# Will this change to a Trainium2 kernel pass its check?

The kernel runs 3 model parts in a row (tinystar, lstm, stablelm) on the 8 cores of one Trainium2 chip. It is written with Tile and Bass and kept as a source tree under src/, which a build step joins into one file. The check builds it, runs it in the instruction-level simulator with the race detector on, and compares the outputs with a reference. The source before the change passes.

## The change

~~~diff
--- a/src/duet.py
+++ b/src/duet.py
@@ -3,7 +3,6 @@
 from src.common.types import Act
 from src.common.warm import warm
 from src.lstm import cell, project, start, steps
-from src.lstm.config import EARLY
 from src.stablelm import attend, heads, load, output
 class Duet:
     def __init__(self, lanes, arena, c, ls, sl, keys, stream, exchange, ins, vectors):
@@ -22,7 +21,6 @@
     def drive(self, i, quarters, step=(0, 1)):
         return lambda s: cell.drive(s, self.arena, self.c, self.ls, i, quarters, step)
     def second_drive(self, s):
-        s.pe.wait(s.dve, s.dve.n)
         self.drive(0, range(4), (1,))(s)
     def columns(self, s):
         load.columns(s, self.arena, self.c, self.sl, 4)
@@ -31,13 +29,8 @@
             warm(s, self.arena, 5, self.c.ident[:], self.ls.w_back[:, 0, :], n)
             s.done(s.pe, self.c.ident)
         return piece
-    def by_step(self, n):
-        return lambda s: s.give(("inputs", n // 2, n % 2), s.dve, cell.by_step(s, s.dve, self.ls, n // 2, n % 2))
-    def own_inputs(self, i):
-        def piece(s):
-            s.sp.wait(s.dve, s.dve.n)
-            project.own_columns(s, self.c, self.ls, i, self.own)
-        return piece
+    def own_inputs(self, s):
+        project.own_columns(s, self.c, self.ls, s.dve)
     def product(self, i):
         return lambda s: project.product(s, self.arena, self.c, self.ls, i, 7)
     def turned_rows(self, i):
@@ -58,8 +51,6 @@
         return lambda s: self.decode.scores(s, g)
     def rows(self, *groups):
         return lambda s: self.decode.rows(s, *groups)
-    def exp(self, s):
-        self.c.table(s, Act.Exp)
     def weigh(self, g):
         return lambda s: self.decode.weigh(s, g)
     def spread(self, g):
@@ -67,34 +58,31 @@
     def pieces(self):
         low, high = (0, 1), (2, 3)
         return (
-            (self.second_drive, self.by_step(2), self.by_step(3), self.own_inputs(0), self.late(3), self.drive(1, low), self.turn(2)),
-            (self.drive(1, high), self.by_step(4), self.by_step(5), self.own_inputs(1), self.columns, self.late(3), self.drive(2, low)),
-            (self.product(0), self.drive(2, (2,)), self.first_rows, self.by_step(6), self.late(3), self.drive(2, (3,)),
+            (self.second_drive, self.late(3), self.drive(1, low), self.turn(2)),
+            (self.drive(1, high), self.own_inputs, self.columns, self.late(3), self.drive(2, low)),
+            (self.product(0), self.drive(2, (2,)), self.first_rows, self.late(3), self.drive(2, (3,)),
              self.turned_rows(0), self.turn(2), self.warm(4)),
-            (self.statistics, self.late(3), self.own_inputs(2), self.drive(3, range(4), (0,))),
-            (self.by_step(7), self.own_inputs(3), self.late(1), self.own_columns, self.qkv(0), self.drive(3, range(4), (1,)),
-             self.turn(2)),
+            (self.statistics, self.late(3), self.drive(3, range(4), (0,))),
+            (self.late(1), self.own_columns, self.qkv(0), self.drive(3, range(4), (1,)), self.turn(2)),
             (self.turn(2), self.late(4), self.qkv(1), self.turn(1), self.rotate, self.turn(1), self.warm(4)),
             (self.product(1), self.queries, self.decode.prepare, self.late(2), self.turn(4), self.scores(0), self.turned_rows(1),
              self.scores(1), self.rows(0)),
-            (self.late(4), self.product(2), self.rows(1), self.exp, self.scores(2), self.weigh(0), self.weigh(1),
+            (self.late(4), self.product(2), self.rows(1), self.scores(2), self.weigh(0), self.weigh(1),
              self.turned_rows(2), self.scores(3), self.rows(2, 3), self.spread(0), self.spread(1)),
         )
     def sends(self):
         ls, sl, gather = self.ls, self.sl, self.exchange.gather
-        inputs = lambda n: lambda: start.send_inputs(ls, self.exchange, n)
         rows = lambda i: lambda: self.outputs.rows(self.exchange, ls, i)
         tokens, store = lambda: self.outputs.tokens(self.exchange, ls), self.outputs
-        return ((inputs(4), inputs(5)), (tokens, inputs(6)), (lambda: gather(sl.x[:], ls.first[:]), inputs(7), store.store_tokens), (), (rows(0),), (),
+        return ((), (tokens,), (lambda: gather(sl.x[:], ls.first[:]), store.store_tokens), (), (rows(0),), (),
                 (rows(1), lambda: store.store_rows(0)), (rows(2),))
     def run(self, outputs):
         self.outputs = outputs
         lanes, arena, c, ls, sl = self.lanes, self.arena, self.c, self.ls, self.sl
-        for n in range(EARLY):
-            start.send_inputs(ls, self.exchange, n, hold=n == 1)
+        start.send_inputs(ls, self.exchange)
         with Section(lanes, "start_state") as s:
             start.start_state(s, arena, c, ls)
-            c.table(s, Act.Sigmoid)
+            c.table(s, Act.Exp)
             load.small(s, self.ins, sl, self.vectors)
             s.sp.wait(s.act, s.act.n)
             self.stream.pump(s, 2)
--- a/src/lstm/cell.py
+++ b/src/lstm/cell.py
@@ -1,4 +1,3 @@
-from src.common import moves
 from src.common.types import P, Act, Alu
 from src.lstm.config import CELL, FORGET, FT, IN, KT, OUT, SEQS
 def gate(arena, i, t, q, n=1):
@@ -8,25 +7,19 @@
     both = p.w_in[:, 0:2, :]
     s.dve.mark(s.lanes.nc.vector.tensor_tensor(both, both, p.w_in[:, FT:KT, :], Alu.add))
     s.hand(s.dve, p.w_in)
-def by_step(s, lane, p, i, t):
-    src = p.xt[2 * i + t]
-    view = src[:].rearrange("p r (f b) -> p f b r", f=FT)
-    n = moves.copy(s, lane, p.xs[i][:, t].rearrange("p f (b r) -> p f b r", r=8), view)
-    s.done(lane, p.xs[i], src)
-    return n
 def drive(s, arena, c, p, i, quarters, steps=(0, 1)):
     nc = s.lanes.nc
-    s.claim(s.pe, *(("inputs", i, t) for t in steps), ("gates", i % 2))
+    s.claim(s.pe, ("gates", i % 2))
     opens = lambda q, t: i > 0 and (q == IN if len(steps) == 2 else t == 0 and q in (IN, OUT))
     for q in quarters:
         for t in steps:
             out = gate(arena, i, t, q)
             for k in range(FT):
-                nc.tensor.matmul(out, lhsT=p.w_in[:, k, q * P:(q + 1) * P], rhs=p.xs[i][:, t, k, :], start=opens(q, t) and k == 0, stop=False,
+                nc.tensor.matmul(out, lhsT=p.w_in[:, k, q * P:(q + 1) * P], rhs=p.inputs(2 * i + t, k), start=opens(q, t) and k == 0, stop=False,
                                  skip_group_check=True)
             last = nc.tensor.matmul(out, lhsT=p.b_in[:, q * P:(q + 1) * P], rhs=c.ones[:, 0:SEQS], start=False, stop=False, skip_group_check=True)
     s.pe.mark(last)
-    s.done(s.pe, p.w_in, p.b_in, p.xs[i], c.ones, arena.pairs[i % 2])
+    s.done(s.pe, p.w_in, p.b_in, *(p.xt[min(2 * i + t, 1)] for t in steps), c.ones, arena.pairs[i % 2])
 def back(s, arena, p, i, t, state):
     nc, counts = s.lanes.nc, []
     for q in range(4):
@@ -43,22 +36,27 @@
     old, new = p.cell[t], p.cell[1 - t]
     flat = p.gate[:].rearrange("p q b -> p (q b)")
     s.act.wait(s.pe, most)
-    sig = s.act.mark(nc.scalar.activation(flat[:, 0:CELL * SEQS], gate(arena, i, t, IN, 2), Act.Sigmoid))
+    half = s.act.mark(nc.scalar.activation(flat[:, 0:CELL * SEQS], gate(arena, i, t, IN, 2), Act.Tanh, scale=0.5))
     tan = s.act.mark(nc.scalar.activation(p.gate[:, CELL, :], gate(arena, i, t, CELL), Act.Tanh))
-    s.dve.wait(s.act, sig)
-    s.dve.mark(nc.vector.tensor_tensor(p.prod[:, 1, :], p.gate[:, FORGET, :], old[:], Alu.mult))
+    s.dve.wait(s.act, half)
+    s.dve.mark(nc.vector.scalar_tensor_tensor(p.prod[:, 1, :], p.gate[:, FORGET, :], 1.0, old[:], Alu.add, Alu.mult))
     s.dve.wait(s.act, tan)
-    s.dve.mark(nc.vector.tensor_tensor(p.prod[:, 0, :], p.gate[:, IN, :], p.gate[:, CELL, :], Alu.mult))
+    s.dve.mark(nc.vector.scalar_tensor_tensor(p.prod[:, 0, :], p.gate[:, IN, :], 1.0, p.gate[:, CELL, :], Alu.add, Alu.mult))
     s.dve.wait_self()
-    n = s.dve.mark(nc.vector.tensor_tensor(new[:], p.prod[:, 0, :], p.prod[:, 1, :], Alu.add))
+    n = s.dve.mark(nc.vector.tensor_tensor(p.prod[:, 1, :], p.prod[:, 0, :], p.prod[:, 1, :], Alu.add))
     s.act.wait(s.pe, ready)
-    out = s.act.mark(nc.scalar.activation(p.gate[:, OUT, :], gate(arena, i, t, OUT), Act.Sigmoid))
+    out = s.act.mark(nc.scalar.activation(p.gate[:, OUT, :], gate(arena, i, t, OUT), Act.Tanh, scale=0.5))
     s.give(("gates", i % 2), s.act, out)
     s.done(s.act, arena.pairs[i % 2])
     s.act.wait(s.dve, n)
-    n = s.act.mark(nc.scalar.activation(p.prod[:, 0, :], new[:], Act.Tanh))
+    n = s.act.mark(nc.scalar.activation(p.prod[:, 0, :], p.prod[:, 1, :], Act.Tanh, scale=0.5))
+    s.dve.wait_self()
+    s.dve.mark(nc.vector.tensor_scalar(new[:], p.prod[:, 1, :], 0.5, None, Alu.mult))
+    s.dve.wait(s.act, out)
+    s.dve.mark(nc.vector.tensor_scalar(p.gate[:, OUT, :], p.gate[:, OUT, :], 0.5, 0.5, Alu.mult, Alu.add))
     s.dve.wait(s.act, n)
-    s.hand(s.act, p.gate, p.prod, new)
+    s.dve.wait_self()
+    s.hand(s.act, p.gate, p.prod)
     s.dve.mark(nc.vector.tensor_tensor(p.send[t][:], p.gate[:, OUT, :], p.prod[:, 0, :], Alu.mult))
     s.hand(s.dve, p.send[t])
     s.hand(s.dve, p.gate, p.prod, *p.cell, skip=1)
--- a/src/lstm/config.py
+++ b/src/lstm/config.py
@@ -3,5 +3,5 @@
 FT = 6
 FIRST_I, PER = 32, 12
 IN, FORGET, CELL, OUT = range(4)
-EARLY = 4
+AHEAD = (1, STEPS - 1)
 
--- a/src/lstm/plan.py
+++ b/src/lstm/plan.py
@@ -1,14 +1,18 @@
 from src.common.types import BF16, F32, P
-from src.lstm.config import FT, HID, KT, PER, SEQS, STEPS
+from src.lstm.config import AHEAD, FT, HID, KT, PER, SEQS, STEPS
 class Plan:
+    def inputs(self, n, k):
+        src = self.xt[0] if n == 0 else self.xt[1]
+        return src[:].rearrange("p r (n f b) -> p n f r b", f=FT, b=PER)[:, max(n - 1, 0), k]
     def __init__(self, arena):
         early = arena.region("act", skip=3072)
-        self.xt = [early.take(f"ls_xt{n}", [P, 8, FT * PER], BF16) for n in range(STEPS)]
+        self.xt = [early.take(f"ls_xt{i}", [P, 8, n * FT * PER], BF16) for i, n in enumerate(AHEAD)]
         act = arena.region("act", skip=12 * 1024)
         self.state = [act.take(f"ls_state{i}", [P, 2, KT, SEQS], BF16) for i in range(4)]
+        h0t = act.at
         self.h0t = act.take("ls_h0t", [P, KT, SEQS], BF16)
-        self.xs = [act.take(f"ls_xs{i}", [P, 2, FT, SEQS], BF16) for i in range(4)]
-        self.xown = act.take("ls_xown", [P, STEPS, SEQS], BF16)
+        self.xown = arena.place("ls_xown", [P, STEPS, SEQS], BF16, h0t)
+        act = arena.region("act", skip=36 * 1024)
         self.send = [act.take(f"ls_send{i}", [P, SEQS], BF16) for i in range(2)]
         self.cell = [act.take(f"ls_cell{i}", [P, SEQS], F32) for i in range(2)]
         self.gate = act.take("ls_gate", [P, 4, SEQS], F32)
--- a/src/lstm/project.py
+++ b/src/lstm/project.py
@@ -1,10 +1,13 @@
 import concourse.bass as bass
 from src.common import moves
 from src.common.types import P, Alu
-from src.lstm.config import FT, KT, SEQS
-def own_columns(s, c, p, i, lane):
-    src = p.xs[i][:, :, bass.ds(c.pid % FT, 1), :].rearrange("p t f b -> p t (f b)")
-    s.load(lane, p.xown[:, 2 * i:2 * i + 2, :], src, p.xown, p.xs[i])
+from src.lstm.config import AHEAD, FT, KT, PER, SEQS
+def own_columns(s, c, p, lane):
+    for i, n in enumerate(AHEAD):
+        src = p.xt[i][:].rearrange("p r (n f b) -> p n f r b", f=FT, b=PER)[:, :, bass.ds(c.pid % FT, 1)]
+        out = p.xown[:, i:i + n, :].rearrange("p n (f r b) -> p n f r b", f=1, r=8)
+        lane.mark((s.lanes.nc.scalar.copy if lane is s.act else s.lanes.nc.vector.tensor_copy)(out, src))
+    s.done(lane, p.xown, *p.xt)
 def product(s, arena, c, p, i, bank):
     nc = s.lanes.nc
     ps = arena.bank(bank)[:, 0:2 * SEQS]
@@ -12,8 +15,11 @@
     for k in range(KT):
         last = nc.tensor.matmul(ps, lhsT=p.w_own[:, k, :], rhs=p.state[i][:, :, k, :], start=k == 0, stop=k == KT - 1)
     s.dve.wait(s.pe, s.pe.mark(last))
-    n = s.dve.mark(nc.vector.scalar_tensor_tensor(p.yt[:].rearrange("p t b -> p (t b)"), ps, p.b_own[:, 0:1],
-                                                  p.xown[:, 2 * i:2 * i + 2, :].rearrange("p t b -> p (t b)"), Alu.add, Alu.add))
+    by_core = lambda t: t.rearrange("p (r b) -> p r b", r=8)
+    for t in range(2):
+        out, x = p.yt[:, t, :].rearrange("p (b r) -> p r b", r=8), by_core(p.xown[:, 2 * i + t, :])
+        last = nc.vector.scalar_tensor_tensor(out, by_core(ps[:, t * SEQS:(t + 1) * SEQS]), p.b_own[:, 0:1], x, Alu.add, Alu.add)
+    n = s.dve.mark(last)
     s.give(bank, s.dve)
     s.give("yt", s.dve, n)
     s.done(s.pe, p.w_own, p.state[i], arena.pairs[bank // 2])
--- a/src/lstm/start.py
+++ b/src/lstm/start.py
@@ -1,7 +1,7 @@
 from src.common import moves
 from src.common.types import P
 from src.lstm import cell
-from src.lstm.config import FIRST_I, KT, PER, SEQS
+from src.lstm.config import AHEAD, FIRST_I, KT, PER, SEQS
 def turned(s, arena, c, p, ready):
     out = p.xsend[:].rearrange("p s f b -> p f s b")
     for h, (lane, first, n) in enumerate(((s.act, 0, 4), (s.dve, 4, 2))):
@@ -14,18 +14,23 @@
         s.done(lane, arena.pairs[3])
     s.done(s.dve, p.y0)
     s.done(s.pe, p.y0, c.ident, arena.pairs[3])
-def send_inputs(p, exchange, n, hold=False):
-    exchange.gather(p.xt[n][:], p.xsend[:, n].rearrange("p f b -> p (f b)"), hold=hold)
+def send_inputs(p, exchange):
+    first = 0
+    for xt, n in zip(p.xt, AHEAD):
+        exchange.gather(xt[:], p.xsend[:, first:first + n].rearrange("p n f b -> p (n f b)"))
+        first += n
 def start_state(s, arena, c, p):
     nc = s.lanes.nc
     ps = arena.bank16(4)
     n = moves.turn(s, c, ps, [p.h0[k // 4][:, k % 4 * P:(k % 4 + 1) * P] for k in range(KT)], slice(0, SEQS))
-    moves.copy_after(s, s.dve, p.h0t[:].rearrange("p k b -> p (k b)"), ps[:, 0:KT * SEQS], (s.pe, n))
+    by_core = lambda t: t.rearrange("p k (r b) -> p k r b", r=8)
+    natural = lambda t: t.rearrange("p (k b r) -> p k r b", r=8, b=PER)
+    moves.copy_after(s, s.dve, by_core(p.h0t[:]), natural(ps[:, 0:KT * SEQS]), (s.pe, n))
     s.hand(s.dve, p.h0t)
     ps = arena.bank16(5)
     nc.tensor.transpose(ps[:, 0:SEQS], p.c0[:], c.ident[0:SEQS, 0:SEQS])
     n = s.pe.mark(nc.tensor.transpose(ps[:, SEQS:SEQS + 1], p.b_row[:], c.ident[0:1, 0:1]))
-    moves.copy_after(s, s.act, p.cell[0][:], ps[:, 0:SEQS], (s.pe, n))
+    moves.copy_after(s, s.act, by_core(p.cell[0][:].unsqueeze(1)), natural(ps[:, 0:SEQS]), (s.pe, n))
     moves.copy(s, s.act, p.b_own[:], ps[:, SEQS:SEQS + 1])
     cell.fold(s, p)
     s.done(s.pe, *p.h0, p.c0, p.b_row, c.ident, arena.pairs[2])
--- a/src/lstm/steps.py
+++ b/src/lstm/steps.py
@@ -7,8 +7,6 @@
         if n == 0:
             state = p.h0t
             cell.back(s, arena, p, 0, 0, state)
-            ready, _ = (cell.by_step(s, s.dve, p, 0, k) for k in range(2))
-            s.pe.wait(s.dve, ready)
             cell.drive(s, arena, c, p, 0, (0, 1, 2), (0,))
             first = most = s.pe.n
             cell.drive(s, arena, c, p, 0, (3,), (0,))
--- a/src/schedule.py
+++ b/src/schedule.py
@@ -15,7 +15,7 @@
 from src.tinystar import layers as tinystar
 from src.tinystar import load as tinystar_load
 from src.tinystar.plan import Plan as TinystarPlan
-SENDS = 2 + 2 * 2 + STEPS + STEPS + 1 + 1 + STEPS // 2 + 2 + 2
+SENDS = 2 + 2 * 2 + 2 + STEPS + 1 + 1 + STEPS // 2 + 2 + 2
 DMAS = RING + 4
 def all_loads(ins, c, ts, ls, sl):
     first, second = tinystar_load.loads(ins, ts, 0), tinystar_load.loads(ins, ts, 1)
--- a/src/stablelm/plan.py
+++ b/src/stablelm/plan.py
@@ -28,11 +28,13 @@
         self.mv = early.take("sl_mv", [P, 2], F32)
         self.rstd = early.take("sl_rstd", [P, 1], F32)
         self.stat = early.take("sl_stat", [P, 8, GROUPS], F32)
-        early = arena.region("act", skip=3 * KB)
+        self.ht = arena.region("act", skip=26112).take("sl_ht", [P, KT, P], BF16)
+        early = arena.region("act", skip=26112 + 4 * KB)
         self.qkv = early.take("sl_qkv", [P, 3 * OWN], F32)
         self.rot = early.take("sl_rot", [P, 2, 8 * 2 * ROT], F32)
         self.qd = early.take("sl_qd", [P, OWN], BF16)
         self.qx = early.take("sl_qx", [P, 2, HEADS, BATCH], BF16)
+        assert early.at <= arena.region("act", skip=36 * KB).at
         late = arena.region("act", skip=8 * KB)
         self.y2all = [late.take(f"sl_y2all{i}", [P, 8, OWN], BF16) for i in range(2)]
         self.xn = arena.region("act", skip=43904).take("sl_xn", [P, HALF], BF16)
@@ -43,13 +45,12 @@
         self.px = [dead.take(f"sl_px{g}", [P, 2, 8, PER], BF16) for g in range(GROUPS)]
         self.conv = dead.take("sl_conv", [P, 2, P], F32)
         assert dead.at <= arena.region("const", skip=11 * KB).at
-        self.ht = arena.region("act", skip=26112).take("sl_ht", [P, KT, P], BF16)
         late = arena.region("act", skip=16 * KB)
         self.m1 = late.take("sl_m1", [P, HEADS, P], BF16)
         self.mix32 = late.take("sl_mix32", [P, OWN], F32)
         self.mixb = late.take("sl_mixb", [P, OWN], BF16)
         self.mixt = [late.take(f"sl_mixt{i}", [P, 2, P // 2], BF16) for i in range(2)]
         self.y2 = [late.take(f"sl_y2{i}", [P, OWN], BF16) for i in range(2)]
-        late = arena.region("act", skip=30 * KB)
+        late = arena.region("act", skip=3 * KB)
         self.mixall = [late.take(f"sl_mixall{i}", [P, 8, 2, P // 2], BF16) for i in range(2)]
 
~~~

## Review

The diff drops the wait of second_drive, the by_step copies, self.exp and the xs tiles, and places xown over h0t in the act region. This look at src/duet.py asks how pieces orders the drives, own_inputs and late around the steps, and which users of the Exp table remain there.

~~~text
$ cat -n src/duet.py | sed -n '1,80p'
1	from src.common import norm
2	from src.common.order import Section
3	from src.common.types import Act
4	from src.common.warm import warm
5	from src.lstm import cell, project, start, steps
6	from src.lstm.config import EARLY
7	from src.stablelm import attend, heads, load, output
8	class Duet:
9	    def __init__(self, lanes, arena, c, ls, sl, keys, stream, exchange, ins, vectors):
10	        self.lanes, self.arena, self.c, self.ls, self.sl, self.stream, self.exchange = lanes, arena, c, ls, sl, stream, exchange
11	        self.keys, self.decode = keys, attend.Decode(lanes.nc, arena, c, sl)
12	        self.own, self.vectors, self.ins = lanes.dma(), vectors, ins
13	    def turn(self, n):
14	        return lambda s: self.keys.turn(s, n)
15	    def pump(self, n):
16	        return lambda s: self.stream.pump(s, n)
17	    def late(self, n):
18	        def piece(s):
19	            s.sp.wait(s.dve, s.dve.n)
20	            self.stream.pump(s, n)
21	        return piece
22	    def drive(self, i, quarters, step=(0, 1)):
23	        return lambda s: cell.drive(s, self.arena, self.c, self.ls, i, quarters, step)
24	    def second_drive(self, s):
25	        s.pe.wait(s.dve, s.dve.n)
26	        self.drive(0, range(4), (1,))(s)
27	    def columns(self, s):
28	        load.columns(s, self.arena, self.c, self.sl, 4)
29	    def warm(self, n):
30	        def piece(s):
31	            warm(s, self.arena, 5, self.c.ident[:], self.ls.w_back[:, 0, :], n)
32	            s.done(s.pe, self.c.ident)
33	        return piece
34	    def by_step(self, n):
35	        return lambda s: s.give(("inputs", n // 2, n % 2), s.dve, cell.by_step(s, s.dve, self.ls, n // 2, n % 2))
36	    def own_inputs(self, i):
37	        def piece(s):
38	            s.sp.wait(s.dve, s.dve.n)
39	            project.own_columns(s, self.c, self.ls, i, self.own)
40	        return piece
41	    def product(self, i):
42	        return lambda s: project.product(s, self.arena, self.c, self.ls, i, 7)
43	    def turned_rows(self, i):
44	        return lambda s: project.turned(s, self.arena, self.c, self.ls, i, 7)
45	    def first_rows(self, s):
46	        project.first_rows(s, self.arena, self.c, self.ls, 6)
47	    def statistics(self, s):
48	        heads.statistics(s, self.sl)
49	    def own_columns(self, s):
50	        load.own_input(s, self.c, self.sl, self.own)
51	    def qkv(self, part):
52	        return lambda s: heads.project(s, self.arena, self.c, self.sl, part)
53	    def rotate(self, s):
54	        heads.rotate(s, self.sl)
55	    def queries(self, s):
56	        heads.spread(s, self.arena, self.c, self.sl, self.decode)
57	    def scores(self, g):
58	        return lambda s: self.decode.scores(s, g)
59	    def rows(self, *groups):
60	        return lambda s: self.decode.rows(s, *groups)
61	    def exp(self, s):
62	        self.c.table(s, Act.Exp)
63	    def weigh(self, g):
64	        return lambda s: self.decode.weigh(s, g)
65	    def spread(self, g):
66	        return lambda s: self.decode.spread(s, g)
67	    def pieces(self):
68	        low, high = (0, 1), (2, 3)
69	        return (
70	            (self.second_drive, self.by_step(2), self.by_step(3), self.own_inputs(0), self.late(3), self.drive(1, low), self.turn(2)),
71	            (self.drive(1, high), self.by_step(4), self.by_step(5), self.own_inputs(1), self.columns, self.late(3), self.drive(2, low)),
72	            (self.product(0), self.drive(2, (2,)), self.first_rows, self.by_step(6), self.late(3), self.drive(2, (3,)),
73	             self.turned_rows(0), self.turn(2), self.warm(4)),
74	            (self.statistics, self.late(3), self.own_inputs(2), self.drive(3, range(4), (0,))),
75	            (self.by_step(7), self.own_inputs(3), self.late(1), self.own_columns, self.qkv(0), self.drive(3, range(4), (1,)),
76	             self.turn(2)),
77	            (self.turn(2), self.late(4), self.qkv(1), self.turn(1), self.rotate, self.turn(1), self.warm(4)),
78	            (self.product(1), self.queries, self.decode.prepare, self.late(2), self.turn(4), self.scores(0), self.turned_rows(1),
79	             self.scores(1), self.rows(0)),
80	            (self.late(4), self.product(2), self.rows(1), self.exp, self.scores(2), self.weigh(0), self.weigh(1),
~~~

The diff of src/duet.py shows run calling start_state, but not the rest of run. This look asks for the remaining lines of run, to learn what follows start_state and how the step loop receives pieces and sends.

~~~text
$ cat -n src/duet.py | sed -n '80,140p'
80	            (self.late(4), self.product(2), self.rows(1), self.exp, self.scores(2), self.weigh(0), self.weigh(1),
81	             self.turned_rows(2), self.scores(3), self.rows(2, 3), self.spread(0), self.spread(1)),
82	        )
83	    def sends(self):
84	        ls, sl, gather = self.ls, self.sl, self.exchange.gather
85	        inputs = lambda n: lambda: start.send_inputs(ls, self.exchange, n)
86	        rows = lambda i: lambda: self.outputs.rows(self.exchange, ls, i)
87	        tokens, store = lambda: self.outputs.tokens(self.exchange, ls), self.outputs
88	        return ((inputs(4), inputs(5)), (tokens, inputs(6)), (lambda: gather(sl.x[:], ls.first[:]), inputs(7), store.store_tokens), (), (rows(0),), (),
89	                (rows(1), lambda: store.store_rows(0)), (rows(2),))
90	    def run(self, outputs):
91	        self.outputs = outputs
92	        lanes, arena, c, ls, sl = self.lanes, self.arena, self.c, self.ls, self.sl
93	        for n in range(EARLY):
94	            start.send_inputs(ls, self.exchange, n, hold=n == 1)
95	        with Section(lanes, "start_state") as s:
96	            start.start_state(s, arena, c, ls)
97	            c.table(s, Act.Sigmoid)
98	            load.small(s, self.ins, sl, self.vectors)
99	            s.sp.wait(s.act, s.act.n)
100	            self.stream.pump(s, 2)
101	            self.keys.turn(s, 4)
102	        for n, (pieces, sends) in enumerate(zip(self.pieces(), self.sends())):
103	            steps.run(lanes, arena, c, ls, n, self.exchange, pieces, sends)
104	            if n == 3:
105	                norm.power(lanes, c, sl, self.exchange.cc.last_trigger)
106	                with Section(lanes, "centre") as s:
107	                    heads.turned(s, arena, c, sl)
108	        self.mix()
109	        outputs.rows(self.exchange, ls, 3)
110	        for half in range(2):
111	            self.exchange.gather(sl.mixall[half][:].rearrange("p r u b -> p r (u b)"), sl.mixt[half][:].rearrange("p u b -> p (u b)"))
112	        for i in range(1, 4):
113	            outputs.store_rows(i)
114	        with Section(lanes, "warm") as s:
115	            warm(s, arena, 0, self.c.ident[:], sl.w[2][:, 0:2, :], 5)
116	            s.done(s.pe, sl.w[2], self.c.ident)
117	        for half in range(2):
118	            output.run(lanes, arena, sl, half)
119	            rows = slice(half * 64, half * 64 + 64)
120	            self.exchange.to_first(sl.y2all[half][rows], sl.y2[half][rows], lambda r: sl.y2all[half][rows, r, :])
121	        for half in range(2):
122	            outputs.store_last(sl.y2all[half], half)
123	    def mix(self):
124	        d = self.decode
125	        with Section(self.lanes, "mix") as s:
126	            self.stream.pump(s, len(self.stream.loads) - self.stream.sent)
127	            d.weigh(s, 2)
128	            d.weigh(s, 3)
129	            d.mix(s, 0)
130	            self.product(3)(s)
131	            d.new_weights(s, 0)
132	            d.mix(s, 1)
133	            self.turned_rows(3)(s)
134	            d.spread(s, 2)
135	            d.take(s, 0)
136	            d.take(s, 1)
137	            self.qkv(2)(s)
138	            d.finish(s, 0)
139	            d.spread(s, 3)
140	            d.mix(s, 2)
~~~

run puts start_state at lines 95-101, then one steps.run per step at 102-103; after the change own_inputs is in the second step and product(0) in the third. From the import at line 2, this look asks what Section, give, claim, done and hand in src/common/order.py really order: tiles, engines or counts.

~~~text
$ cat -n src/common/order.py | sed -n '1,80p'
1	class Lane:
2	    def __init__(self, engine, sem):
3	        self.engine, self.sem, self.n, self.seen = engine, sem, 0, {}
4	    def mark(self, inst, by=1):
5	        inst.then_inc(self.sem, by)
6	        self.n += by
7	        return self.n
8	    def wait(self, other, n):
9	        if n > self.seen.get(other, 0):
10	            self.engine.wait_ge(other.sem, n)
11	            self.seen[other] = n
12	    def wait_self(self):
13	        self.wait(self, self.n)
14	class Lanes:
15	    def __init__(self, tc, dmas):
16	        nc = tc.nc
17	        self.tc, self.nc = tc, nc
18	        self.spare = [tc.alloc_semaphore(f"dma{i}") for i in range(dmas)]
19	        self.pe = Lane(nc.tensor, tc.alloc_semaphore("lane_pe"))
20	        self.act = Lane(nc.scalar, tc.alloc_semaphore("lane_act"))
21	        self.dve = Lane(nc.vector, tc.alloc_semaphore("lane_dve"))
22	        self.pool = Lane(nc.gpsimd, tc.alloc_semaphore("lane_pool"))
23	        self.sp = Lane(nc.sync, None)
24	        self.dmas = []
25	    def dma(self):
26	        lane = Lane(None, self.spare.pop(0))
27	        self.dmas.append(lane)
28	        return lane
29	class Section:
30	    def __init__(self, lanes, name):
31	        self.lanes, self.name, self.keys, self.credits, self.arrivals = lanes, name, {}, {}, {}
32	        self.ends, self.hands, self.banks = {}, [], {}
33	        self.pe, self.act, self.dve, self.pool, self.sp = lanes.pe, lanes.act, lanes.dve, lanes.pool, lanes.sp
34	    def _all(self):
35	        return [self.pe, self.act, self.dve, self.pool, self.sp, *self.lanes.dmas]
36	    def __enter__(self):
37	        for lane in self._all():
38	            lane.n, lane.seen = 0, {}
39	        self.guard = self.lanes.tc.tile_critical(name=self.name, done=self.keys)
40	        self.guard.__enter__()
41	        return self
42	    def done(self, lane, *tensors):
43	        self.banks.update({(lane, t.name): (lane.n, t) for t in tensors if t.name.startswith("banks")})
44	        self.ends.setdefault(lane, {}).update((t.name, t) for t in tensors if not t.name.startswith("banks"))
45	    def hand(self, lane, *tensors, skip=0):
46	        self.hands.append((lane, lane.n + skip, tensors))
47	    def early(self, lane, *tensors):
48	        lane.engine.clobber_nop([lane.engine.lower_ap(t[:]) for t in tensors])
49	    def give(self, what, lane, n=None):
50	        self.credits.setdefault(what, []).append((lane, lane.n if n is None else n))
51	    def claim(self, lane, *what):
52	        for one in what:
53	            for other, n in self.credits.pop(one, ()):
54	                lane.wait(other, n)
55	    def arrived(self, lane, tensor):
56	        for dma, n in self.arrivals.get(tensor.name, ()):
57	            lane.wait(dma, n)
58	    def load(self, lane, out, in_, *tensors, engine=None, run=None):
59	        cap = {"max_dma_last_dim": run} if run else {}
60	        n = lane.mark((engine or self.lanes.nc.sync).dma_start(out=out, in_=in_, **cap), 16)
61	        if tensors:
62	            self.done(lane, *tensors)
63	        return n
64	    def __exit__(self, *args):
65	        if args[0] is None:
66	            for (lane, _), (n, bank) in self.banks.items():
67	                self.keys.setdefault((lane.sem, n), []).append(bank[:])
68	            for lane, n, tensors in self.hands:
69	                self.keys.setdefault((lane.sem, min(n, lane.n)), []).extend(t[:] for t in tensors)
70	            for lane in self._all():
71	                if lane.n:
72	                    self.keys.setdefault((lane.sem, lane.n), []).extend(t[:] for t in self.ends.get(lane, {}).values())
73	        return self.guard.__exit__(*args)
~~~

The lines of src/duet.py show late waiting on s.dve.n before it pumps the stream, and steps.run taking pieces and sends. This look, from the hunk in src/lstm/steps.py, asks in which Section the drives and pieces run and where the exchange of send and state is issued.

~~~text
$ cat -n src/lstm/steps.py | sed -n '1,60p'
1	from src.common.order import Section
2	from src.lstm import cell
3	def run(lanes, arena, c, p, n, exchange, pieces, after):
4	    i, t = divmod(n, 2)
5	    with Section(lanes, f"step{n}") as s:
6	        s.early(s.pe, arena.pairs[i % 2])
7	        if n == 0:
8	            state = p.h0t
9	            cell.back(s, arena, p, 0, 0, state)
10	            ready, _ = (cell.by_step(s, s.dve, p, 0, k) for k in range(2))
11	            s.pe.wait(s.dve, ready)
12	            cell.drive(s, arena, c, p, 0, (0, 1, 2), (0,))
13	            first = most = s.pe.n
14	            cell.drive(s, arena, c, p, 0, (3,), (0,))
15	            ready = s.pe.n
16	            s.done(s.pe, state)
17	        else:
18	            state = p.state[(n - 1) // 2]
19	            first, most, ready = cell.back(s, arena, p, i, t, state[:, (n - 1) % 2])
20	            s.hand(s.pe, state)
21	        cell.advance(s, arena, p, i, t, most, ready)
22	        s.sp.wait(s.pe, first)
23	        for piece in pieces:
24	            piece(s)
25	    exchange.gather(p.state[i][:, t], p.send[t][:])
26	    for piece in after:
27	        piece()
~~~

order.py lines 29-73 show that a Section resets counts, that credits live within one Section, and that its keys go to tile_critical as done=. steps.py lines 7-16 show h0t read in step 0. Hazard one: the moved tiles may share act bytes with others. Which tiles does src place in the act region, and where are region, place and take defined?

~~~text
$ grep -rnE 'region\(|def (region|place|take|bank|bank16)|\.place\(|act_|(late|early|act|dead)\.take\(' src
src/tinystar/start.py:30:    gap = arena.region("act", skip=36 * 1024).take("gap", [P, 2 * P], F32)
src/tinystar/plan.py:6:        act = arena.region("act")
src/tinystar/plan.py:7:        self.x = [act.take(f"ts_x{h}", [P, part.stop - part.start], F32) for h, part in enumerate(PARTS)]
src/tinystar/plan.py:8:        self.kvall = [act.take("ts_kvall0", [P, 8, P], BF16)]
src/tinystar/plan.py:10:        self.wkv = [act.take("ts_wkv0", [P, KT, P], BF16)]
src/tinystar/plan.py:11:        act = arena.region("act", skip=12 * 1024)
src/tinystar/plan.py:12:        self.kvall.append(act.take("ts_kvall1", [P, 8, P], BF16))
src/tinystar/plan.py:14:        self.wkv.append(act.take("ts_wkv1", [P, KT, P], BF16))
src/tinystar/plan.py:15:        self.xn = act.take("ts_xn", [P, D], BF16)
src/tinystar/plan.py:16:        self.ht = act.take("ts_ht", [P, KT, P], BF16)
src/tinystar/plan.py:17:        self.qt = act.take("ts_qt", [P, GROUPS, 512], BF16)
src/tinystar/plan.py:18:        self.kt = act.take("ts_kt", [P, JT, P], BF16)
src/tinystar/plan.py:19:        self.kv = act.take("ts_kv", [P, P], BF16)
src/tinystar/plan.py:20:        self.vrow = act.take("ts_vrow", [P, JT, P], BF16)
src/tinystar/plan.py:21:        self.vt = act.take("ts_vt", [P, JT, E + 2], BF16)
src/tinystar/plan.py:22:        self.st = act.take("ts_st", [P, 2, 6], F32)
src/tinystar/plan.py:23:        self.mv = act.take("ts_mv", [P, 2], F32)
src/tinystar/plan.py:24:        self.rstd = act.take("ts_rstd", [P, 1], F32)
src/tinystar/plan.py:25:        self.top = act.take("ts_top", [P, 12], BF16)
src/tinystar/plan.py:27:        self.pt = [act.take(f"ts_pt{i}", [P, 512], BF16) for i in range(4)]
src/tinystar/plan.py:28:        self.htx = [arena.place(f"ts_htx{l}", [P, KT, P], BF16, at) for l, at in enumerate(wkv)]
src/tinystar/plan.py:29:        self.part, self.partx = (arena.place(f"ts_{name}", [P, D], BF16, pt + at) for name, at in (("part", 0), ("partx", 2048)))
src/tinystar/plan.py:30:        self.inv = act.take("ts_inv", [P, 4], F32)
src/tinystar/plan.py:31:        self.quotient = act.take("ts_quotient", [P, 4, E], BF16)
src/tinystar/plan.py:32:        self.mix = act.take("ts_mix", [P, KT, P], BF16)
src/tinystar/plan.py:33:        self.hid = act.take("ts_hid", [P, 2, UT, P], BF16)
src/tinystar/plan.py:34:        self.tokens = arena.region("act", skip=37 * 1024).take("ts_tokens", [P, D], BF16)
src/tinystar/plan.py:35:        const = arena.region("const", skip=2048)
src/tinystar/plan.py:37:        late = arena.region("act", skip=43904)
src/tinystar/plan.py:39:        self.maskt = late.take("ts_maskt", [P, 2, P], BF16)
src/tinystar/plan.py:45:        ring = arena.region("ring")
src/common/arena.py:15:    def take(self, name, shape, dtype):
src/common/arena.py:22:        return self.arena.place(name, shape, dtype, at)
src/common/arena.py:29:    def place(self, name, shape, dtype, at):
src/common/arena.py:31:    def region(self, name, skip=0):
src/common/arena.py:34:    def bank(self, i, n=1):
src/common/arena.py:37:    def bank16(self, i, n=1):
src/common/stream.py:23:    def take(self):
src/common/consts.py:7:        region = arena.region("const")
src/lstm/plan.py:5:        early = arena.region("act", skip=3072)
(100 lines in all)
~~~

duet.py line 97 shows c.table without its definition. Hazards two and three: a dynamic slice by c.pid now runs on the vector engine, and Tanh runs under the Exp table. Where are pid and table defined and used, and which activations run in src?

~~~text
$ grep -rnE '\bpid\b|def table|\.table\(|Act\.[A-Z]|hold' src
src/duet.py:62:        self.c.table(s, Act.Exp)
src/duet.py:94:            start.send_inputs(ls, self.exchange, n, hold=n == 1)
src/duet.py:97:            c.table(s, Act.Sigmoid)
src/outputs.py:5:    def __init__(self, nc, outs, pid):
src/outputs.py:6:        self.nc, self.outs, self.pid = nc, outs, pid
src/outputs.py:17:                               cond=self.pid < 1)
src/outputs.py:22:            self.nc.sync.dma_start(out=rows, in_=self.y1[i][:, :, k * P:(k + 1) * P], cond=self.pid < 1)
src/outputs.py:25:        self.nc.sync.dma_start(out=self.outs[2][rows, :], in_=y2[rows].rearrange("b r n -> b (r n)"), cond=self.pid < 1)
src/tinystar/project.py:44:                lane.mark(nc.scalar.activation(dst, src, Act.Identity, bias=bias, scale=SCALE))
src/tinystar/project.py:61:        c.table(s, Act.Exp)
src/tinystar/ffn.py:58:            n = s.act.mark(nc.scalar.activation(p.hid[:, side, t, :], arena.bank(bank)[:, i * P:(i + 1) * P], Act.Gelu_apprx_tanh,
src/tinystar/ffn.py:72:        c.table(s, Act.Gelu_apprx_tanh)
src/tinystar/attend.py:84:        self.weighed[g, unit] = s.act.mark(self.nc.scalar.activation(p.pt[n % 4][:, 0:cols], self.arena.bank(bank)[:, 0:cols], Act.Exp))
src/tinystar/load.py:6:    view = ins["tinystar_x"].rearrange("(i c) d -> i c d", c=8)[:, bass.ds(c.pid, 1), :]
src/schedule.py:44:    outputs = Outputs(nc, outs, c.pid)
src/common/norm.py:28:    return lane.mark(nc.scalar.activation(out, ps, Act.Identity, bias=bias, scale=gain))
src/common/consts.py:14:        self.pid = nc.partition_id()
src/common/consts.py:26:            self.table(s, Act.Exp)
src/common/consts.py:32:        return s.load(self.loaded, self.core[:], self.count[:, bass.ds(self.pid, 1)], self.core, self.count)
src/common/consts.py:33:    def table(self, s, function):
src/common/exchange.py:16:    def gather(self, every, mine, pattern="R p f -> S p R f", hold=False):
src/common/exchange.py:20:        self.cc.wait_inc(sem, inc, acquire=[every], block_collective=hold)
src/common/exchange.py:26:            self.cc.remote_dma(other, mine, remote_sem=sem, pid=peer.peer_pid, routing_id=peer.peer_routing_id, dma_engine_mask=peer.peer_dma_mask)
src/common/exchange.py:35:            self.cc.remote_dma(slot(r), mine, remote_sem=sem, pid=peer.peer_pid, routing_id=peer.peer_routing_id, dma_engine_mask=peer.peer_dma_mask)
src/lstm/start.py:17:def send_inputs(p, exchange, n, hold=False):
src/lstm/start.py:18:    exchange.gather(p.xt[n][:], p.xsend[:, n].rearrange("p f b -> p (f b)"), hold=hold)
src/lstm/project.py:6:    src = p.xs[i][:, :, bass.ds(c.pid % FT, 1), :].rearrange("p t f b -> p t (f b)")
src/lstm/cell.py:46:    sig = s.act.mark(nc.scalar.activation(flat[:, 0:CELL * SEQS], gate(arena, i, t, IN, 2), Act.Sigmoid))
src/lstm/cell.py:47:    tan = s.act.mark(nc.scalar.activation(p.gate[:, CELL, :], gate(arena, i, t, CELL), Act.Tanh))
src/lstm/cell.py:55:    out = s.act.mark(nc.scalar.activation(p.gate[:, OUT, :], gate(arena, i, t, OUT), Act.Sigmoid))
src/lstm/cell.py:59:    n = s.act.mark(nc.scalar.activation(p.prod[:, 0, :], new[:], Act.Tanh))
src/lstm/load.py:5:def gate_columns(pid, w, src):
src/lstm/load.py:7:    return Load(w, *((w[:, :, q * P:(q + 1) * P], view[:, q, bass.ds(pid, 1), :, :].rearrange("p c k u -> p (c k) u")) for q in range(4)))
src/lstm/load.py:8:def own(pid, view):
src/lstm/load.py:9:    return view[:, bass.ds(pid, 1)]
src/lstm/load.py:12:    b_in = Load(p.b_in, *((p.b_in[:, q * P:(q + 1) * P], bias[:, q, bass.ds(c.pid, 1), :].rearrange("o c u -> o (c u)")) for q in range(4)))
src/lstm/load.py:13:    c0 = own(c.pid, ins["lstm_c0"].rearrange("b (c u) -> b c u", c=8)).rearrange("b c u -> b (c u)")
src/lstm/load.py:14:    b_row = own(c.pid, ins["lstm_b_o"].rearrange("(o c n) -> o c n", o=1, c=8)).rearrange("o c n -> o (c n)")
src/lstm/load.py:15:    w_own = own(c.pid, ins["lstm_w_o"].rearrange("(k p) (c u) -> p c k u", p=P, c=8)).rearrange("p c k u -> p (c k) u")
src/lstm/load.py:17:    return [gate_columns(c.pid, p.w_back, ins["lstm_w_back"]), gate_columns(c.pid, p.w_in, ins["lstm_w_in"]), *h0, Load(p.c0, (p.c0[:], c0)),
(43 lines in all)
~~~

The first grep names src/common/arena.py lines 15-37 for region and place but cut its list at 40 lines; the second names src/common/exchange.py lines 16-35 and, in src/duet.py, the table switches at lines 62 and 97. This look asks how gather orders its write of xt, what hold blocked, and whose semaphores it uses.

~~~text
$ cat -n src/common/exchange.py | sed -n '1,45p'
1	from concourse import mybir
2	from concourse.replica_groups import get_cc_xor_peer_info
3	from src.common.types import CORES, GROUPS
4	NODE = 128
5	class Exchange:
6	    def __init__(self, tc, sems, buffers):
7	        self.tc, self.used = tc, 0
8	        self.open = tc.collective(replica_groups=GROUPS, shared_outs=buffers, sems=sems)
9	    def __enter__(self):
10	        self.cc = self.open.__enter__()
11	        return self
12	    def __exit__(self, *args):
13	        if args[0] is None:
14	            assert self.used == len(self.cc.sems), f"{self.used} sends"
15	        return self.open.__exit__(*args)
16	    def gather(self, every, mine, pattern="R p f -> S p R f", hold=False):
17	        sem = self.cc.sems[self.used]
18	        self.used += 1
19	        inc = self.cc.remote_dma_broadcast_einops(every, mine, remote_sem=sem, repeat=pattern)
20	        self.cc.wait_inc(sem, inc, acquire=[every], block_collective=hold)
21	    def to_peer(self, other, mine):
22	        sem = self.cc.sems[self.used]
23	        self.used += 1
24	        for arm in self.tc.SwitchCoreId([mybir.EngineType.Pool], n=NODE):
25	            peer = get_cc_xor_peer_info(arm.logical, 1)
26	            self.cc.remote_dma(other, mine, remote_sem=sem, pid=peer.peer_pid, routing_id=peer.peer_routing_id, dma_engine_mask=peer.peer_dma_mask)
27	        self.cc.wait_inc(sem, get_cc_xor_peer_info(0, 1).peer_dma_mask.bit_count(), acquire=[other])
28	    def to_first(self, every, mine, slot):
29	        sem = self.cc.sems[self.used]
30	        self.used += 1
31	        peers = [get_cc_xor_peer_info(r, r) for r in range(CORES)]
32	        for arm in self.tc.SwitchCoreId([mybir.EngineType.Pool], n=NODE):
33	            r = arm.logical % CORES
34	            peer = get_cc_xor_peer_info(arm.logical, r)
35	            self.cc.remote_dma(slot(r), mine, remote_sem=sem, pid=peer.peer_pid, routing_id=peer.peer_routing_id, dma_engine_mask=peer.peer_dma_mask)
36	            if r == 0:
37	                self.cc.wait_inc(sem, sum(p.peer_dma_mask.bit_count() for p in peers), acquire=[every])
~~~

The hunk in src/stablelm/plan.py moves qkv and mixall, and the cut list of takers did not reach that file. This look asks which tiles lie there, with their sizes and skips, so that overlaps with state, xt and xown can be computed.

~~~text
$ cat -n src/stablelm/plan.py | sed -n '1,60p'
1	from src.common.types import BF16, F32, P
2	from src.stablelm.config import BATCH, CHUNK, GROUPS, HALF, HEADS, KT, OWN, PER, ROT, RUN
3	KB = 1024
4	VALUES = (("ring", 45 * KB), ("ring", 18 * KB), ("ring", 27 * KB), ("ring", 36 * KB), ("raw", 0), ("ring", 0), ("keys", 0), ("keys", 8 * KB))
5	class Plan:
6	    def __init__(self, arena):
7	        const = arena.region("const", skip=14 * KB + 512)
8	        self.rows = const.take("sl_rows", [2 * KT, P], BF16)
9	        self.vec = const.take("sl_vec", [P, 2 * KT], F32)
10	        self.bias = const.take("sl_bias", [1, 3 * OWN], BF16)
11	        self.cs16 = const.take("sl_cs16", [P, 4, ROT], BF16)
12	        self.cs = const.take("sl_cs", [P, 4, ROT], F32)
13	        self.stack = const.take("sl_stack", [P, OWN // HEADS], BF16)
14	        self.place = const.take("sl_place", [P, PER], F32)
15	        self.quarter = const.take("sl_quarter", [P, GROUPS], F32)
16	        self.w = [arena.region("ring", skip=skip * KB).take(f"sl_w{n}", [P, KT, OWN], BF16) for n, skip in (("q", 0), ("k", 9), ("v", 54))]
17	        self.w_o = arena.region("ring", skip=9 * KB).take("sl_w_o", [P, KT, OWN], BF16)
18	        keys = arena.region("keys")
19	        self.keys = [keys.take(f"sl_k{i}", [P, CHUNK, P, 2], BF16) for i in range(BATCH // CHUNK)]
20	        keys = arena.region("keys", skip=P)
21	        self.raw = [keys.take(f"sl_raw{i}", [P, CHUNK, RUN], BF16) for i in range(BATCH // CHUNK)]
22	        places = [(name, skip + at) for name, skip in VALUES for at in (0, 4 * KB)]
23	        self.values = [arena.region(name, skip=skip).take(f"sl_v{i}", [P, CHUNK, RUN], BF16) for i, (name, skip) in enumerate(places)]
24	        early = arena.region("act")
25	        self.x = early.take("sl_x", [P, 8, P], BF16)
26	        self.xown = early.take("sl_xown", [P, OWN], BF16)
27	        self.st = early.take("sl_st", [P, 2, 6], F32)
28	        self.mv = early.take("sl_mv", [P, 2], F32)
29	        self.rstd = early.take("sl_rstd", [P, 1], F32)
30	        self.stat = early.take("sl_stat", [P, 8, GROUPS], F32)
31	        early = arena.region("act", skip=3 * KB)
32	        self.qkv = early.take("sl_qkv", [P, 3 * OWN], F32)
33	        self.rot = early.take("sl_rot", [P, 2, 8 * 2 * ROT], F32)
34	        self.qd = early.take("sl_qd", [P, OWN], BF16)
35	        self.qx = early.take("sl_qx", [P, 2, HEADS, BATCH], BF16)
36	        late = arena.region("act", skip=8 * KB)
37	        self.y2all = [late.take(f"sl_y2all{i}", [P, 8, OWN], BF16) for i in range(2)]
38	        self.xn = arena.region("act", skip=43904).take("sl_xn", [P, HALF], BF16)
39	        dead = arena.region("const", skip=2 * KB)
40	        self.scores = dead.take("sl_scores", [P, GROUPS, P], F32)
41	        self.back = dead.take("sl_back", [P, GROUPS, P], BF16)
42	        self.weights = dead.take("sl_weights", [P, GROUPS, P], BF16)
43	        self.px = [dead.take(f"sl_px{g}", [P, 2, 8, PER], BF16) for g in range(GROUPS)]
44	        self.conv = dead.take("sl_conv", [P, 2, P], F32)
45	        assert dead.at <= arena.region("const", skip=11 * KB).at
46	        self.ht = arena.region("act", skip=26112).take("sl_ht", [P, KT, P], BF16)
47	        late = arena.region("act", skip=16 * KB)
48	        self.m1 = late.take("sl_m1", [P, HEADS, P], BF16)
49	        self.mix32 = late.take("sl_mix32", [P, OWN], F32)
50	        self.mixb = late.take("sl_mixb", [P, OWN], BF16)
51	        self.mixt = [late.take(f"sl_mixt{i}", [P, 2, P // 2], BF16) for i in range(2)]
52	        self.y2 = [late.take(f"sl_y2{i}", [P, OWN], BF16) for i in range(2)]
53	        late = arena.region("act", skip=30 * KB)
54	        self.mixall = [late.take(f"sl_mixall{i}", [P, 8, 2, P // 2], BF16) for i in range(2)]
~~~

exchange.py lines 16-20 show that gather writes every core's xt remotely, and that hold only sets block_collective on the wait. duet.py line 94 set it for n == 1 and the change drops it. Hazard four: a peer writes xt while old bytes are live there. What does the library do with block_collective?

~~~text
$ grep -rnE 'block_collective|def wait_inc|last_trigger|acquire' lib/concourse
(library or docs, not printed)
~~~

The list names open_sends.py line 656, a message that mentions block_collective, and was cut before tile.py could appear. So hold may serve a limit on open sends instead of the order of memory. This look asks what open_sends.py counts and what it rejects.

~~~text
$ cat -n lib/concourse/open_sends.py | sed -n '600,670p'
(library or docs, not printed)
~~~

The message in open_sends.py lines 600-670 speaks of a send that counts on its local_sem; exchange.py line 19 passes a remote_sem. Whether that limit applies here those lines did not show. From the diff's names and the assert on qkv: which lines of src still use xs, EARLY or xown, which read yt, h0t and send, and what are ROT, HEADS, BATCH?

~~~text
$ grep -rnE '^(BATCH|HEADS|ROT|OWN|D|KT|HID|STEPS|SEQS|PER|FT|PARTS|HALF)\b.*=|^[A-Z, ]*(BATCH|HEADS|ROT|STEPS|SEQS)[A-Z, ]* = |\.xs\b|[pl]s?\.xown|EARLY|\.yt\b|h0t\b|\.send\[|\.cell\[|own_inputs|(p|ls)\.state\b' src
src/duet.py:6:from src.lstm.config import EARLY
src/duet.py:36:    def own_inputs(self, i):
src/duet.py:70:            (self.second_drive, self.by_step(2), self.by_step(3), self.own_inputs(0), self.late(3), self.drive(1, low), self.turn(2)),
src/duet.py:71:            (self.drive(1, high), self.by_step(4), self.by_step(5), self.own_inputs(1), self.columns, self.late(3), self.drive(2, low)),
src/duet.py:74:            (self.statistics, self.late(3), self.own_inputs(2), self.drive(3, range(4), (0,))),
src/duet.py:75:            (self.by_step(7), self.own_inputs(3), self.late(1), self.own_columns, self.qkv(0), self.drive(3, range(4), (1,)),
src/duet.py:93:        for n in range(EARLY):
src/tinystar/config.py:2:TOKENS, D, HEADS, E, FFN = 1024, 768, 12, 64, 3072
src/tinystar/config.py:3:KT = D // 128
src/tinystar/config.py:10:PARTS = (slice(0, 512), slice(512, D))
src/schedule.py:47:    buffers = [*(t[:] for t in (*ts.kvall, *ts.htx, ts.partx, *ls.xt, *ls.state, sl.x, *sl.mixall, *sl.y2all)), *outputs.buffers()]
src/lstm/config.py:1:STEPS, SEQS, HID = 8, 96, 1024
src/lstm/config.py:2:KT = HID // 128
src/lstm/config.py:3:FT = 6
src/lstm/config.py:6:EARLY = 4
src/lstm/start.py:23:    moves.copy_after(s, s.dve, p.h0t[:].rearrange("p k b -> p (k b)"), ps[:, 0:KT * SEQS], (s.pe, n))
src/lstm/start.py:24:    s.hand(s.dve, p.h0t)
src/lstm/start.py:28:    moves.copy_after(s, s.act, p.cell[0][:], ps[:, 0:SEQS], (s.pe, n))
src/lstm/start.py:33:    s.done(s.act, p.cell[0], p.b_own, arena.pairs[2])
src/lstm/project.py:6:    src = p.xs[i][:, :, bass.ds(c.pid % FT, 1), :].rearrange("p t f b -> p t (f b)")
src/lstm/project.py:7:    s.load(lane, p.xown[:, 2 * i:2 * i + 2, :], src, p.xown, p.xs[i])
src/lstm/project.py:13:        last = nc.tensor.matmul(ps, lhsT=p.w_own[:, k, :], rhs=p.state[i][:, :, k, :], start=k == 0, stop=k == KT - 1)
src/lstm/project.py:15:    n = s.dve.mark(nc.vector.scalar_tensor_tensor(p.yt[:].rearrange("p t b -> p (t b)"), ps, p.b_own[:, 0:1],
src/lstm/project.py:16:                                                  p.xown[:, 2 * i:2 * i + 2, :].rearrange("p t b -> p (t b)"), Alu.add, Alu.add))
src/lstm/project.py:19:    s.done(s.pe, p.w_own, p.state[i], arena.pairs[bank // 2])
src/lstm/project.py:20:    s.done(s.dve, p.yt, p.b_own, p.xown, arena.pairs[bank // 2])
src/lstm/project.py:24:    n = moves.turn(s, c, ps, [p.yt[:, t, :] for t in range(2)])
src/lstm/project.py:26:    s.done(s.pe, p.yt, c.ident, arena.pairs[bank // 2])
src/lstm/project.py:32:    n = moves.turn(s, c, ps, [p.yt[:].rearrange("p t b -> p (t b)")[:, 0:P]])
src/lstm/project.py:34:    s.done(s.pe, p.yt)
src/lstm/cell.py:14:    n = moves.copy(s, lane, p.xs[i][:, t].rearrange("p f (b r) -> p f b r", r=8), view)
src/lstm/cell.py:15:    s.done(lane, p.xs[i], src)
src/lstm/cell.py:25:                nc.tensor.matmul(out, lhsT=p.w_in[:, k, q * P:(q + 1) * P], rhs=p.xs[i][:, t, k, :], start=opens(q, t) and k == 0, stop=False,
src/lstm/cell.py:29:    s.done(s.pe, p.w_in, p.b_in, p.xs[i], c.ones, arena.pairs[i % 2])
src/lstm/cell.py:43:    old, new = p.cell[t], p.cell[1 - t]
src/lstm/cell.py:62:    s.dve.mark(nc.vector.tensor_tensor(p.send[t][:], p.gate[:, OUT, :], p.prod[:, 0, :], Alu.mult))
src/lstm/cell.py:63:    s.hand(s.dve, p.send[t])
src/lstm/plan.py:9:        self.h0t = act.take("ls_h0t", [P, KT, SEQS], BF16)
src/lstm/plan.py:10:        self.xs = [act.take(f"ls_xs{i}", [P, 2, FT, SEQS], BF16) for i in range(4)]
src/lstm/plan.py:17:        self.yt = act.take("ls_yt", [P, 2, SEQS], BF16)
(52 lines in all)
~~~

Still open is the dynamic slice: c.pid is nc.partition_id() at consts.py line 14 and the printed slices of it feed DMA loads, while own_columns would now use it in a vector copy. Do the library's definitions give that value to the vector engine too, and what does block_collective mean?

~~~text
$ grep -rnE 'def partition_id|block_collective.*(bool|if|:)|partition_id\(.*engines|def last_trigger|registers? .*partition.?id' lib/concourse
(library or docs, not printed)
~~~

The printed part of the src grep showed xs read only by lines the diff replaces, SEQS 96, KT 8 and FT 6, and schedule.py line 47 sharing xt and mixall; it was cut before the stablelm constants. The library grep named partition_id and tile.py line 734 without their bodies. The vector-engine slice, the qx assert and block_collective stay open. Does the changed kernel pass?

## Verdict

1. The change sends xt in two gathers, reads them in core order, replaces Sigmoid by Tanh and moves xown, qkv and mixall.
2. Gates: second_drive loses its wait, but drive still claims ("gates", 0), and advance gives it at the last ACT gate read; Lane.wait (order.py 8-11) makes PE wait. Closed.
3. Cell: 0.5 factors give the same sigmoid and state. ACT overwrites prod[:, 0] after the DVE sum; DVE waits for itself around each dependent step. Closed.
4. Memory: xt needs 8*(1+7)*72*2 = 9216 bytes, 3072 to 12288. h0t starts at 12288+4*3072 = 24576; xown needs 8*96*2 = 1536 and ends at 26112, where ht starts. h0t is released by step 0's done. send stays at 36864. Closed, given Section keys.
5. mixall (from 3072) overlies xt, last read by the drives of step 4; peers likely send mixall only after later state gathers from every core. Likely closed.
6. Order: h0t, cell[0] and xt are core-major; product writes yt in natural order. SENDS counts the two xt gathers. Closed.
7. Open: the vector copy sliced by c.pid, the qx assert (constants unread), and the dropped hold. The early xt bytes overlie layer-0 tiles that peers have likely left before anyone sends. The slice weighs most; it likely lowers normally, so the kernel likely passes.

Forecast: passes.

## The check

~~~text
tile_stack_tinystar_lstm_stablelm.py: 35 modules, 1680 lines
Relative error of output 0 in the simulator: 4.581e-03
Relative error of output 1 in the simulator: 4.905e-03
Relative error of output 2 in the simulator: 5.984e-03
1 passed
~~~

## What the pass rests on

The check passed, with output errors of 4.581e-03 to 5.984e-03, which shows no cause. The new in-place update of gate OUT on the vector engine reads what the scalar engine writes inside the same Section. This look at src/lstm/cell.py asks where the gates lie in the banks and which wait in advance orders that update.

~~~text
$ cat -n src/lstm/cell.py | sed -n '1,62p'
1	from src.common.types import P, Act, Alu
2	from src.lstm.config import CELL, FORGET, FT, IN, KT, OUT, SEQS
3	def gate(arena, i, t, q, n=1):
4	    bank = t if q < OUT else 1 - t
5	    return arena.bank(2 * (i % 2) + bank)[:, q * SEQS:(q + n) * SEQS]
6	def fold(s, p):
7	    both = p.w_in[:, 0:2, :]
8	    s.dve.mark(s.lanes.nc.vector.tensor_tensor(both, both, p.w_in[:, FT:KT, :], Alu.add))
9	    s.hand(s.dve, p.w_in)
10	def drive(s, arena, c, p, i, quarters, steps=(0, 1)):
11	    nc = s.lanes.nc
12	    s.claim(s.pe, ("gates", i % 2))
13	    opens = lambda q, t: i > 0 and (q == IN if len(steps) == 2 else t == 0 and q in (IN, OUT))
14	    for q in quarters:
15	        for t in steps:
16	            out = gate(arena, i, t, q)
17	            for k in range(FT):
18	                nc.tensor.matmul(out, lhsT=p.w_in[:, k, q * P:(q + 1) * P], rhs=p.inputs(2 * i + t, k), start=opens(q, t) and k == 0, stop=False,
19	                                 skip_group_check=True)
20	            last = nc.tensor.matmul(out, lhsT=p.b_in[:, q * P:(q + 1) * P], rhs=c.ones[:, 0:SEQS], start=False, stop=False, skip_group_check=True)
21	    s.pe.mark(last)
22	    s.done(s.pe, p.w_in, p.b_in, *(p.xt[min(2 * i + t, 1)] for t in steps), c.ones, arena.pairs[i % 2])
23	def back(s, arena, p, i, t, state):
24	    nc, counts = s.lanes.nc, []
25	    for q in range(4):
26	        for k in range(KT):
27	            last = nc.tensor.matmul(gate(arena, i, t, q), lhsT=p.w_back[:, k, q * P:(q + 1) * P], rhs=state[:, k, :],
28	                                    start=i + t == 0 and q in (IN, OUT) and k == 0, stop=k == KT - 1, skip_group_check=True)
29	            if (q, k) in ((IN, 0), (CELL, KT - 1), (OUT, KT - 1)):
30	                counts.append(s.pe.mark(last))
31	    s.done(s.pe, p.w_back, arena.pairs[i % 2])
32	    s.give(p.w_back.name, s.pe)
33	    return counts
34	def advance(s, arena, p, i, t, most, ready):
35	    nc = s.lanes.nc
36	    old, new = p.cell[t], p.cell[1 - t]
37	    flat = p.gate[:].rearrange("p q b -> p (q b)")
38	    s.act.wait(s.pe, most)
39	    half = s.act.mark(nc.scalar.activation(flat[:, 0:CELL * SEQS], gate(arena, i, t, IN, 2), Act.Tanh, scale=0.5))
40	    tan = s.act.mark(nc.scalar.activation(p.gate[:, CELL, :], gate(arena, i, t, CELL), Act.Tanh))
41	    s.dve.wait(s.act, half)
42	    s.dve.mark(nc.vector.scalar_tensor_tensor(p.prod[:, 1, :], p.gate[:, FORGET, :], 1.0, old[:], Alu.add, Alu.mult))
43	    s.dve.wait(s.act, tan)
44	    s.dve.mark(nc.vector.scalar_tensor_tensor(p.prod[:, 0, :], p.gate[:, IN, :], 1.0, p.gate[:, CELL, :], Alu.add, Alu.mult))
45	    s.dve.wait_self()
46	    n = s.dve.mark(nc.vector.tensor_tensor(p.prod[:, 1, :], p.prod[:, 0, :], p.prod[:, 1, :], Alu.add))
47	    s.act.wait(s.pe, ready)
48	    out = s.act.mark(nc.scalar.activation(p.gate[:, OUT, :], gate(arena, i, t, OUT), Act.Tanh, scale=0.5))
49	    s.give(("gates", i % 2), s.act, out)
50	    s.done(s.act, arena.pairs[i % 2])
51	    s.act.wait(s.dve, n)
52	    n = s.act.mark(nc.scalar.activation(p.prod[:, 0, :], p.prod[:, 1, :], Act.Tanh, scale=0.5))
53	    s.dve.wait_self()
54	    s.dve.mark(nc.vector.tensor_scalar(new[:], p.prod[:, 1, :], 0.5, None, Alu.mult))
55	    s.dve.wait(s.act, out)
56	    s.dve.mark(nc.vector.tensor_scalar(p.gate[:, OUT, :], p.gate[:, OUT, :], 0.5, 0.5, Alu.mult, Alu.add))
57	    s.dve.wait(s.act, n)
58	    s.dve.wait_self()
59	    s.hand(s.act, p.gate, p.prod)
60	    s.dve.mark(nc.vector.tensor_tensor(p.send[t][:], p.gate[:, OUT, :], p.prod[:, 0, :], Alu.mult))
61	    s.hand(s.dve, p.send[t])
62	    s.hand(s.dve, p.gate, p.prod, *p.cell, skip=1)
~~~

cell.py shows it: gate OUT lies at bank 2 * (i % 2) + 1 - t, advance writes its tanh at line 48, and line 55 is the wait on that count ahead of the in-place update at line 56. Line 57 comes after it. Does the kernel fail when line 55 alone is taken away, and with which check?

Line 55 of src/lstm/cell.py orders the new vector-engine update of p.gate[:, OUT, :] at line 56 behind the scalar-engine tanh that writes it at line 48. Apart from line 55, the vector engine in advance has waited on the scalar engine before line 56 only for half and tan, both earlier. Line 57 waits for a later count, but only after line 56. Inside one Section nothing else printed orders the two, so without line 55 read and write of the OUT gate are unordered, and the update may work on old bytes.

~~~diff
--- a/src/lstm/cell.py
+++ b/src/lstm/cell.py
@@ -52,7 +52,6 @@
     n = s.act.mark(nc.scalar.activation(p.prod[:, 0, :], p.prod[:, 1, :], Act.Tanh, scale=0.5))
     s.dve.wait_self()
     s.dve.mark(nc.vector.tensor_scalar(new[:], p.prod[:, 1, :], 0.5, None, Alu.mult))
-    s.dve.wait(s.act, out)
     s.dve.mark(nc.vector.tensor_scalar(p.gate[:, OUT, :], p.gate[:, OUT, :], 0.5, 0.5, Alu.mult, Alu.add))
     s.dve.wait(s.act, n)
     s.dve.wait_self()
~~~

The race detector likely stops the run with RaceCondition on ls_gate, between the activation of line 48 and the tensor_scalar of line 56. In step 0 the check for unwritten or foreign bytes may speak first.

~~~text
tile_stack_tinystar_lstm_stablelm.py: 35 modules, 1679 lines
E   concourse.bass_interp.WorkerRaceCondition: Worker process crashed during simulation: 1 (exit code 1), 2 (exit code 1), 3 (exit code 1), 4 (exit code 1), 5 (exit code 1), 6 (exit code 1), 7 (exit code 1), 8 (exit code 1)
E   Worker 1 raised bass_rust.RaceCondition: Single-core race (core 0)
E   READ(timed_kernel/ls_gate_155) without proper synchronization with prior op WRITE(timed_kernel/ls_gate_155) which is Activation instruction #158, but this READ is only synchronized with Activation instructions through #157.
E   Prior Instruction I-2712 : ACT Activation wait:S[lane_pe]>=199 out=[dt.float32@timed_kernel/ls_gate_155_set+288:[[384, 128], [1, 96]]] in=[dt.float32@banks01_set+800:[[1024, 128], [1, 96]], 0, 0.5, 0] func=ActivationFunctionType.Tanh  update:S[lane_act]++1 layer=timed_kernel
E   Current Instruction I-2717 : DVE TensorScalarPtr out=[dt.float32@timed_kernel/ls_gate_155_set+288:[[384, 128], [1, 96]]] in=[dt.float32@timed_kernel/ls_gate_155_set+288:[[384, 128], [1, 96]], 0.5, 0.5] op0=AluOpType.mult reverse0=False op1=AluOpType.add reverse1=False apply_transpose=False is_tensor_scalar_addr=False is_scalar_tensor_tensor=False is_tensor_tensor_scan=False negate_second_output=False  update:S[lane_dve]++1 layer=timed_kernel
E   Prior WRITE AP: PhysicalAccessPattern(ap=[[384, 128], [1, 96]], offset=288, dtype=dt.float32, dynamic_ap_info=None, memref='timed_kernel/ls_gate_155', memsetref='timed_kernel/ls_gate_155_set', shape_register=None, bass_ap=None)
E   Current READ AP: PhysicalAccessPattern(ap=[[384, 128], [1, 96]], offset=288, dtype=dt.float32, dynamic_ap_info=None, memref='timed_kernel/ls_gate_155', memsetref='timed_kernel/ls_gate_155_set', shape_register=None, bass_ap=None)
E   Shadow view of prior WRITE:974
E   Shadow view of current READ:974
E   Prior Instruction Traceback:
E     File "test_sim_stack_tinystar_lstm_stablelm.py", line 1161, in test_tile_stack_tinystar_lstm_stablelm
E       _rtest()
E     File "test_sim_stack_tinystar_lstm_stablelm.py", line 867, in test_tile_stack_tinystar_lstm_stablelm
E       _ret = tile_stack_tinystar_lstm_stablelm_kernel(tc, ins, outs)
E     File "src/main.py:10, in tile_stack_tinystar_lstm_stablelm_kernel
E       schedule__run(tc, ins, outs)
E     File "src/schedule.py:51, in schedule__run
E       duet__Duet(lanes, arena, c, ls, sl, keys, stream, exchange, ins, vectors).run(outputs)
E     File "src/duet.py:91, in run
E       lstm_steps__run(lanes, arena, c, ls, n, self.exchange, pieces, sends)
E     File "src/lstm/steps.py:19, in lstm_steps__run
E       lstm_cell__advance(s, arena, p, i, t, most, ready)
E     File "src/lstm/cell.py:48, in lstm_cell__advance
E       out = s.act.mark(nc.scalar.activation(p.gate[:, lstm_config__OUT, :], lstm_cell__gate(arena, i, t, lstm_config__OUT), common_types__Act.Tanh, scale=0.5))
E   Current Instruction Traceback:
E     File "test_sim_stack_tinystar_lstm_stablelm.py", line 1161, in test_tile_stack_tinystar_lstm_stablelm
E       _rtest()
E     File "test_sim_stack_tinystar_lstm_stablelm.py", line 867, in test_tile_stack_tinystar_lstm_stablelm
E       _ret = tile_stack_tinystar_lstm_stablelm_kernel(tc, ins, outs)
E     File "src/main.py:10, in tile_stack_tinystar_lstm_stablelm_kernel
E       schedule__run(tc, ins, outs)
E     File "src/schedule.py:51, in schedule__run
E       duet__Duet(lanes, arena, c, ls, sl, keys, stream, exchange, ins, vectors).run(outputs)
E     File "src/duet.py:91, in run
E       lstm_steps__run(lanes, arena, c, ls, n, self.exchange, pieces, sends)
E     File "src/lstm/steps.py:19, in lstm_steps__run
E       lstm_cell__advance(s, arena, p, i, t, most, ready)
E     File "src/lstm/cell.py:55, in lstm_cell__advance
E       s.dve.mark(nc.vector.tensor_scalar(p.gate[:, lstm_config__OUT, :], p.gate[:, lstm_config__OUT, :], 0.5, 0.5, common_types__Alu.mult, common_types__Alu.add))
E   caused by RuntimeError: in instruction I-2717: OpDebugInfo(OpDebugInfoData { op_name: None, tensorizer_id: None, filename: Some("tile_stack_tinystar_lstm_stablelm.py"), lineno: Some(355), bass_funcname: Some("lstm_cell__advance"), kernel_name: Some("test_tile_stack_tinystar_lstm_stablelm:timed_kernel"), 
E   (The other workers' errors are in this exception's `raised`, and on stderr.)
1 failed
~~~

## Why

In `advance` of src/lstm/cell.py, line 48 lets the scalar engine write the OUT quarter of ls_gate, and line 56 lets the vector engine rescale it in place. Line 55 makes the vector engine wait for `out`, the lane_act count of that write. The changed kernel passed; with line 55 alone removed, the run stopped with RaceCondition on ls_gate: the write was Activation #158, and the read was synchronized only through #157. The runs isolate that wait alone, not the moved tiles, the dropped hold or the vector copy sliced by c.pid.

In `advance`, before the change and as passed, a wait on lane_act that covered the write of the OUT gate preceded the vector engine's first read of it, and both versions held; without such a wait before that read, the run failed.

Read before the verdict: src/duet.py:1-80, src/duet.py:80-140, src/common/order.py:1-80, src/lstm/steps.py:1-60, src/common/exchange.py:1-45, src/stablelm/plan.py:1-60, lib/concourse/open_sends.py:600-670.
